# Will this change to a Trainium2 kernel pass its check?

The kernel runs 3 model parts in a row (gptneo, difft, gpt2xl) on the 8 cores of one Trainium2 chip. It is written with Tile and Bass and kept as a source tree under src/, which a build step joins into one file. The check builds it, runs it in the instruction-level simulator with the race detector on, and compares the outputs with a reference. The source before the change passes.

## The change

~~~diff
--- a/src/common/exchange.py
+++ b/src/common/exchange.py
@@ -1,42 +1,66 @@
+from contextlib import contextmanager
 from src.common.types import GROUPS
-SENT_RING = 8
+RING = 8
+IN_FLIGHT = 2
 class Exchange:
     def __init__(self, mesh, name, tiles):
         self.mesh, self.name, self.tiles, self.waited, self.arrived = mesh, name, tiles, False, {}
         ctx = mesh.ctx
-        self.ready = ctx.tc.alloc_semaphore(f"ready_{name}")
-        local, done = mesh.sent(), {}
-        with ctx.tc.tile_critical(name=f"open_{name}", done=done):
-            signal = ctx.nc.gpsimd.remote_sem_update_broadcast(self.ready, local, release=[t[:] for t in tiles], bir_kernel_barrier=GROUPS if mesh.first else None)
-            done[(local, signal.ins.local_sem_inc())] = [t[:] for t in tiles]
+        self.ready = ctx.tc.alloc_semaphore(f"ready_{name}", fresh=True)
+        with mesh.section(f"open_{name}", [t[:] for t in tiles]):
+            signal = ctx.nc.gpsimd.remote_sem_update_broadcast(self.ready, mesh.signalled, release=[t[:] for t in tiles], bir_kernel_barrier=GROUPS if mesh.first else None)
         self.all_ready = signal.ins.remote_sem_inc()
+        mesh.signals += signal.ins.local_sem_inc()
         mesh.first = False
     def _send(self, piece, send, **pattern):
-        ctx, tile = self.mesh.ctx, self.tiles[piece]
-        arrived, local, done = ctx.tc.alloc_semaphore(f"got_{self.name}_{piece}"), self.mesh.sent(), {}
-        with ctx.tc.tile_critical(name=f"send_{self.name}_{piece}", done=done):
+        mesh, tile = self.mesh, self.tiles[piece]
+        mesh.retire()
+        arrived = mesh.ctx.tc.alloc_semaphore(f"got_{self.name}_{piece}", fresh=True)
+        local = mesh.ctx.tc.alloc_semaphore(f"sent_{self.name}_{piece}")
+        with mesh.section(f"send_{self.name}_{piece}", [tile[:], send]):
             if not self.waited:
-                ctx.nc.gpsimd.wait_ge(self.ready, self.all_ready)
-            go = ctx.nc.gpsimd.remote_dma_broadcast_einops(tile[:], send, arrived, local, **pattern)
-            done[(local, go.ins.local_sem_inc())] = [tile[:], send]
+                mesh.ctx.nc.gpsimd.wait_ge(self.ready, self.all_ready)
+            go = mesh.ctx.nc.gpsimd.remote_dma_broadcast_einops(tile[:], send, arrived, local, **pattern)
         self.waited, self.arrived[piece] = True, (arrived, go.ins.remote_sem_inc())
-    def wait(self, engine, piece):
-        if piece in self.arrived:
-            (sem, count), here, tile = self.arrived.pop(piece), self.mesh.sent(), self.tiles[piece][:]
-            with self.mesh.ctx.tc.tile_critical(name=f"wait_{self.name}_{piece}", done={(here, 1): [tile]}):
-                engine.clobber_nop([engine.lower_ap(tile)])
-                engine.wait_ge(sem, count).then_inc(here, 1)
+        mesh.flying.append((mesh.phase, f"{self.name}_{piece}", local, go.ins.local_sem_inc(), send))
     def scatter(self, piece, send):
         self._send(piece, send, rearrange="R p S f -> S p R f")
     def gather(self, piece, send):
         self._send(piece, send, repeat="R p f -> S p R f")
+    def wait(self, engine, piece):
+        if piece in self.arrived:
+            (sem, count), tile = self.arrived.pop(piece), self.tiles[piece][:]
+            self.mesh.await_(engine, f"{self.name}_{piece}", sem, count, tile)
 class Mesh:
     def __init__(self, ctx):
-        self.ctx, self.first, self.count = ctx, True, 0
-        self.ring = [ctx.tc.alloc_semaphore(f"sent_{i}") for i in range(SENT_RING)]
-    def sent(self):
+        self.ctx, self.first, self.count, self.phase, self.flying = ctx, True, 0, 0, []
+        self.signals, self.signalled = 0, ctx.tc.alloc_semaphore("signalled")
+        self.ring = [ctx.tc.alloc_semaphore(f"step_{i}") for i in range(RING)]
+    def _step(self):
         self.count += 1
-        return self.ring[self.count % SENT_RING]
+        return self.ring[self.count % RING]
+    @contextmanager
+    def section(self, name, tensors):
+        step = self._step()
+        with self.ctx.tc.tile_critical(name=name, done={(step, 1): tensors}):
+            yield
+            self.ctx.nc.gpsimd.nop().then_inc(step, 1)
+    def await_(self, engine, name, sem, count, tensor):
+        step = self._step()
+        with self.ctx.tc.tile_critical(name=f"wait_{name}", done={(step, 1): [tensor]}):
+            engine.clobber_nop([engine.lower_ap(tensor)])
+            engine.wait_ge(sem, count).then_inc(step, 1)
+    def retire(self, keep=IN_FLIGHT):
+        while self.flying and (len(self.flying) > keep or self.flying[0][0] < self.phase):
+            _, name, sem, count, send = self.flying.pop(0)
+            self.await_(self.ctx.nc.gpsimd, f"sent_{name}", sem, count, send)
+    def next_phase(self):
+        self.retire(len(self.flying))
+        self.phase += 1
+    def close(self):
+        self.retire(0)
+        with self.section("close", []):
+            self.ctx.nc.gpsimd.wait_ge(self.signalled, self.signals)
     def open(self, name, tiles):
         return Exchange(self, name.replace(".", "_"), tiles)
 def gather_dram(ctx, recv, send, stream=None):
--- a/src/common/stream.py
+++ b/src/common/stream.py
@@ -3,10 +3,16 @@
 class Stream:
     def __init__(self, ctx):
         self.ctx, self.sems, self.next = ctx, [ctx.tc.alloc_semaphore(f"stream_{i}") for i in range(RING)], 0
+        self.behind = None
+    def gate(self, arrival):
+        self.behind = arrival
     def load(self, tile, pieces):
         tc, sem = self.ctx.tc, self.sems[self.next % RING]
         self.next += 1
         with tc.tile_critical(name=f"load_{self.next}", done={(sem, 16 * len(pieces)): [tile[:]]}):
+            if self.behind:
+                self.ctx.nc.sync.wait_ge(*self.behind)
+                self.behind = None
             for out, in_ in pieces:
                 self.ctx.nc.sync.dma_start(out=out, in_=in_).then_inc(sem, 16)
 class Panels:
--- a/src/common/vectors.py
+++ b/src/common/vectors.py
@@ -1,24 +1,27 @@
 from src.common.types import BF16, F32
 class Columns:
-    def __init__(self, ctx, name, vectors):
-        nc, self.at = ctx.nc, {}
+    def __init__(self, ctx, name, vectors, queue):
+        nc, self.at, self.ctx, self.name = ctx.nc, {}, ctx, name
         rows = sum(-(-v.shape[0] // 128) for _, v in vectors)
         assert rows <= 128
-        stage = ctx.work.tile([128, 128], BF16, name="vec_stage", tag="vec_stage")
-        nc.vector.memset(stage[:], 0.0)
+        stage = self.stage = ctx.arena.new(f"{name}.rows", [128, 128], BF16)
+        nc.gpsimd.memset(stage[:], 0.0)
         row = 0
         for key, v in vectors:
             full, rest = divmod(v.shape[0], 128)
             if full:
-                nc.scalar.dma_start(out=stage[row : row + full, :], in_=v[0 : full * 128].rearrange("(r c) -> r c", c=128))
+                queue.dma_start(out=stage[row : row + full, :], in_=v[0 : full * 128].rearrange("(r c) -> r c", c=128))
             if rest:
-                nc.scalar.dma_start(out=stage[row + full : row + full + 1, 0:rest], in_=v[full * 128 : full * 128 + rest].rearrange("(r c) -> r c", r=1))
+                queue.dma_start(out=stage[row + full : row + full + 1, 0:rest], in_=v[full * 128 : full * 128 + rest].rearrange("(r c) -> r c", r=1))
             self.at[key] = (row, full + bool(rest))
             row += full + bool(rest)
+        self.rows = rows
+    def turn(self):
+        ctx, rows = self.ctx, self.rows
         bank = ctx.tp()
-        nc.tensor.transpose(bank[:, 0:rows], stage[0:rows, :], ctx.arena["c.ident"][0:rows, 0:rows])
-        self.tile = ctx.arena.new(name, [128, rows], F32)
-        nc.vector.tensor_copy(out=self.tile[:], in_=bank[:, 0:rows])
+        ctx.nc.tensor.transpose(bank[:, 0:rows], self.stage[0:rows, :], ctx.arena["c.ident"][0:rows, 0:rows])
+        self.tile = ctx.arena.new(self.name, [128, rows], F32)
+        ctx.nc.vector.tensor_copy(out=self.tile[:], in_=bank[:, 0:rows])
     def __call__(self, key, k=None):
         row, n = self.at[key]
         return self.tile[:, row : row + n] if k is None else self.tile[:, row + k : row + k + 1]
--- a/src/difft/config.py
+++ b/src/difft/config.py
@@ -9,8 +9,8 @@
     return OWN * len(CHUNKS[c])
 def first_slot(c):
     return OWN if c == "a" else 0
-_AT = {"a": dict(h0="g.ub", qkv="g.db", att="g.db", o="g.db", mid="d.fa", up="d.fa", dn="d.fa", fin="d.qb"),
-       "b": dict(h0="d.fa", qkv="d.qb", att="d.ab", o="d.ab", mid="x.a", up="d.fb", dn="d.fb", fin="end")}
+_AT = {"a": dict(o1="d.fa", dn1="d.qb", mid1="d.qb", h0="g.ub", qkv="g.db", att="g.db", o="g.db", mid="d.fa", up="d.fa", dn="d.fa", fin="d.qb"),
+       "b": dict(o1="x.a", dn1="x.f", mid1="d.fb", h0="d.fa", qkv="d.qb", att="d.ab", o="d.ab", mid="x.a", up="d.fb", dn="d.fb", fin="end")}
 def _per_chunk(name, size, first, last):
     return {f"d.{name}.{c}": (size(c), _AT[c].get(first, first), _AT[c].get(last, last)) for c in CHUNKS}
 BUFFERS = {
@@ -19,6 +19,8 @@
     "d.wgu": (KD * 2 * HID * 2, "g.db", "d.fb"),
     "d.wdn": (KF * D * 2, "g.db", "d.fb"),
     "d.cols": (24 * 4, "load", "x.a"),
+    "d.cols.rows": (256, "load", "g.qb"),
+    "d.raw": (768 + 384, "load", "g.qb"),
     "d.trig": (4 * 2 * 48 * 2, "load", "d.qb"),
     "d.gh": (VE * 4, "load", "d.ab"),
     "d.cut": (4, "load", "d.ab"),
@@ -29,14 +31,14 @@
     **_per_chunk("h0n", lambda c: KD * tokens(c) * 2, "qkv", "qkv"),
     **_per_chunk("qT", lambda c: 2 * tokens(c) * 2, "qkv", "att"),
     **_per_chunk("mixT", lambda c: 2 * tokens(c) * 2, "att", "o"),
-    **_per_chunk("so", lambda c: KD * tokens(c) * 2, "o", "o"),
+    **_per_chunk("so", lambda c: KD * tokens(c) * 2, "o", "o1"),
     **_per_chunk("ro", lambda c: KD * tokens(c) * 2, "o", "mid"),
     **_per_chunk("yo", lambda c: KD * slots(c) * 2, "mid", "mid"),
     **_per_chunk("x1", lambda c: KD * slots(c) * 4, "mid", "fin"),
-    **_per_chunk("hs", lambda c: KD * slots(c) * 2, "mid", "up"),
+    **_per_chunk("hs", lambda c: KD * slots(c) * 2, "mid", "mid1"),
     **_per_chunk("hag", lambda c: KD * tokens(c) * 2, "mid", "up"),
     **_per_chunk("hid", lambda c: KF * tokens(c) * 2, "up", "dn"),
-    **_per_chunk("sd", lambda c: KD * tokens(c) * 2, "dn", "dn"),
+    **_per_chunk("sd", lambda c: KD * tokens(c) * 2, "dn", "dn1"),
     **_per_chunk("rd", lambda c: KD * tokens(c) * 2, "dn", "fin"),
     **_per_chunk("y", lambda c: KD * slots(c) * 2, "fin", "end"),
     **_per_chunk("nat", lambda c: D * 2, "fin", "end"),
--- a/src/difft/load.py
+++ b/src/difft/load.py
@@ -17,13 +17,18 @@
     w["dn"].load(ctx.stream, [(slice(0, D), ins["difft_w_mdown"])])
 def small(ctx):
     nc, ins, arena = ctx.nc, ctx.ins, ctx.arena
-    ctx.d = Columns(ctx, "d.cols", [(n, ins[f"difft_{n}"]) for n in ("g_a", "g_m")])
+    ctx.d = Columns(ctx, "d.cols", [(n, ins[f"difft_{n}"]) for n in ("g_a", "g_m")], nc.scalar)
     trig = arena.new("d.trig", [128, 2, 4, 48], BF16)
     for j, n in enumerate(("cos", "sin")):
         nc.scalar.dma_start(out=trig[:, j, :, :], in_=ins[f"difft_{n}"].rearrange("(g p) a -> p g a", p=128))
-    lam = ctx.work.tile([128, 4, 96], BF16, name="lam", tag="lam")
+    lam, raw = arena.piece("d.raw", 0, [128, 4, 96], BF16), arena.piece("d.raw", 768, [128, VE], BF16)
     nc.scalar.dma_start(out=lam[:].rearrange("p a b -> p (a b)"), in_=ins["difft_lam"].rearrange("a b -> (a b)").partition_broadcast(128))
-    prod, dots = ctx.work.tile([128, 2, 96], F32, name="lam_prod", tag="lam_prod"), ctx.tiny("lam_dots", 2)
+    nc.scalar.dma_start(out=raw[:], in_=ins["difft_g_h"][:].partition_broadcast(128))
+    ctx.d_raw = lam, raw
+def work(ctx):
+    nc, arena, (lam, raw) = ctx.nc, ctx.arena, ctx.d_raw
+    ctx.d.turn()
+    prod, dots = ctx.sums.tile([128, 2, 96], F32, name="lam_prod", tag="scaled"), ctx.tiny("lam_dots", 2)
     pairs = lam[:].rearrange("p (m two) e -> p m two e", two=2)
     nc.vector.tensor_tensor(out=prod[:], in0=pairs[:, :, 0, :], in1=pairs[:, :, 1, :], op=ALU.mult)
     nc.vector.tensor_reduce(out=dots[:], in_=prod[:], axis=AXIS.X, op=ALU.add)
@@ -31,7 +36,5 @@
     cut = arena.new("d.cut", [128, 1], F32)
     nc.vector.tensor_tensor(out=cut[:], in0=dots[:, 0:1], in1=dots[:, 1:2], op=ALU.subtract)
     nc.vector.tensor_scalar_add(out=cut[:], in0=cut[:], scalar1=LAM0)
-    raw = ctx.work.tile([128, VE], BF16, name="gh_raw", tag="gh_raw")
-    nc.scalar.dma_start(out=raw[:], in_=ins["difft_g_h"][:].partition_broadcast(128))
     nc.vector.tensor_copy(out=arena.new("d.gh", [128, VE], F32)[:], in_=raw[:])
 
--- a/src/gpt2xl/config.py
+++ b/src/gpt2xl/config.py
@@ -12,6 +12,7 @@
     "x.wup": (KD * HID * 2, "x.a", "x.f"),
     "x.wdn": (KF * D * 2, "d.fb", "x.f"),
     "x.cols": (91 * 4, "load", "end"),
+    "x.cols.rows": (256, "load", "g.qb"),
     "x.mask": (4, "load", "x.a"),
     "x.kT": (2 * B * PITCH * 2, "d.fa", "x.a"),
     "x.v": (B * 256 * 2, "d.ab", "x.a"),
--- a/src/gpt2xl/load.py
+++ b/src/gpt2xl/load.py
@@ -23,12 +23,12 @@
 def small(ctx):
     ins = ctx.ins
     own = [(n, ins[f"gpt2xl_{n}"][ctx.mine(192, QKV)]) for n in ("b_q", "b_k", "b_v")]
-    ctx.x = Columns(ctx, "x.cols", own + [(n, ins[f"gpt2xl_{n}"]) for n in ("g_a", "b_a", "b_o", "g_m", "b_m", "b_down", "b_up")])
+    ctx.x = Columns(ctx, "x.cols", own + [(n, ins[f"gpt2xl_{n}"]) for n in ("g_a", "b_a", "b_o", "g_m", "b_m", "b_down", "b_up")], ctx.nc.sync)
     counts = np.ones((8, 128, 1), np.float32)
     counts[0:7, 64:128] = 0.0
     table = ctx.nc.inline_tensor(counts, name="head_counts")
     mask = ctx.arena.new("x.mask", [128, 1], F32)
-    ctx.nc.scalar.dma_start(out=mask[:], in_=table[ctx.mine(1, 1), :, :].rearrange("r p o -> p (r o)"))
+    ctx.nc.sync.dma_start(out=mask[:], in_=table[ctx.mine(1, 1), :, :].rearrange("r p o -> p (r o)"))
 def _past(ctx, tile, name, b):
     src = ctx.ins[name][b : b + STAGE, ctx.mine(3, 4), :, :]
     ctx.stream.load(tile, [(tile[:, :, h, :], src[:, h, :, :].rearrange("b s e -> s b e")) for h in range(4)])
--- a/src/gptneo/config.py
+++ b/src/gptneo/config.py
@@ -7,8 +7,8 @@
     return 128 * len(CHUNKS[c])
 def slots(c):
     return OWN * len(CHUNKS[c])
-_AT = {"a": dict(qkv="g.qa", att="g.qb", o="g.qb", mid="g.ob", up="g.fa", dn="g.fa", fin="g.ub", next="g.db", d_mid="d.fa"),
-       "b": dict(qkv="g.qb", att="g.ob", o="g.ob", mid="g.fa", up="g.ub", dn="g.db", fin="d.fa", next="d.qb", d_mid="x.a")}
+_AT = {"a": dict(o1="g.ob", dn1="g.ub", qkv="g.qa", att="g.qb", o="g.qb", mid="g.ob", up="g.fa", dn="g.fa", fin="g.ub", next="g.db", d_mid="d.fa"),
+       "b": dict(o1="g.fa", dn1="d.fa", qkv="g.qb", att="g.ob", o="g.ob", mid="g.fa", up="g.ub", dn="g.db", fin="d.fa", next="d.qb", d_mid="x.a")}
 def _per_chunk(name, size, first, last):
     return {f"g.{name}.{c}": (size(c), _AT[c].get(first, first), _AT[c].get(last, last)) for c in CHUNKS}
 BUFFERS = {
@@ -19,25 +19,27 @@
     "g.wup": (KD * HID * 2, "load", "g.ub"),
     "g.wdn": (KF * D * 2, "load", "g.db"),
     "g.cols1": (32 * 4, "load", "load"),
+    "g.cols1.rows": (256, "load", "load"),
+    "g.cols.rows": (256, "load", "g.qb"),
     "g.cols": (72 * 4, "load", "d.fa"),
     "g.kT": (HEADS * T * 2, "g.qa", "g.ob"),
     "g.v": (5 * HEADS * E * 2, "g.qa", "g.ob"),
-    "g.xT": (KD * 80 * 4, "load", "g.fa"),
-    "g.xmean": (80 * 4, "load", "g.fa"),
-    "g.own": (D * 2, "load", "g.qa"),
+    "g.xT": (KD * 80 * 4, "g.qb", "g.fa"),
+    "g.xmean": (80 * 4, "g.qb", "g.fa"),
+    "g.own": (D * 2, "load", "g.qb"),
     "g.xn": (D * 2, "load", "g.qa"),
-    **_per_chunk("h0s", lambda c: KD * slots(c) * 2, "load", "g.qa"),
+    **_per_chunk("h0s", lambda c: KD * slots(c) * 2, "load", "g.qb"),
     **_per_chunk("h0", lambda c: KD * tokens(c) * 2, "load", "qkv"),
     **_per_chunk("qT", lambda c: HEADS * tokens(c) * 2, "qkv", "att"),
     **_per_chunk("mixT", lambda c: HEADS * tokens(c) * 2, "att", "o"),
-    **_per_chunk("so", lambda c: KD * tokens(c) * 2, "o", "o"),
+    **_per_chunk("so", lambda c: KD * tokens(c) * 2, "o", "o1"),
     **_per_chunk("ro", lambda c: KD * tokens(c) * 2, "o", "mid"),
     **_per_chunk("yo", lambda c: KD * slots(c) * 2, "mid", "mid"),
     **_per_chunk("x1", lambda c: KD * slots(c) * 4, "mid", "fin"),
     **_per_chunk("hs", lambda c: KD * slots(c) * 2, "mid", "up"),
     **_per_chunk("hag", lambda c: KD * tokens(c) * 2, "mid", "up"),
     **_per_chunk("hid", lambda c: KF * tokens(c) * 2, "up", "dn"),
-    **_per_chunk("sd", lambda c: KD * tokens(c) * 2, "dn", "dn"),
+    **_per_chunk("sd", lambda c: KD * tokens(c) * 2, "dn", "dn1"),
     **_per_chunk("rd", lambda c: KD * tokens(c) * 2, "dn", "fin"),
     **_per_chunk("y", lambda c: KD * slots(c) * 2, "fin", "d_mid"),
     **_per_chunk("nat", lambda c: D * 2, "fin", "next"),
--- a/src/gptneo/load.py
+++ b/src/gptneo/load.py
@@ -16,13 +16,14 @@
         w[name].load(ctx.stream, [(slice(0, cols), ins[src])])
     for n in ("k", "q", "v"):
         panels(n, D, HEADS * E, 8, f"gptneo_w_{n}")
+    ctx.stream.gate(ctx.h0["b"].exchange.arrived[1])
     panels("o", HEADS * E, D, 2, "gptneo_w_o")
     panels("up", D, HID, 4, "gptneo_w_up")
     panels("dn", HID, D, 2, "gptneo_w_down")
 def columns(ctx):
-    ctx.g1 = Columns(ctx, "g.cols1", [(n, ctx.ins[f"gptneo_{n}"]) for n in ("g_a", "b_a")])
+    ctx.g1 = Columns(ctx, "g.cols1", [(n, ctx.ins[f"gptneo_{n}"]) for n in ("g_a", "b_a")], ctx.nc.scalar)
 def more_columns(ctx):
-    ctx.g = Columns(ctx, "g.cols", [(n, ctx.ins[f"gptneo_{n}"]) for n in ("b_o", "g_m", "b_m", "b_down", "b_up")])
+    ctx.g = Columns(ctx, "g.cols", [(n, ctx.ins[f"gptneo_{n}"]) for n in ("b_o", "g_m", "b_m", "b_down", "b_up")], ctx.nc.scalar)
 def residual(ctx):
     nc, own = ctx.nc, ctx.arena["g.own"]
     xT = ctx.arena.new("g.xT", [128, KD, 80], F32)
--- a/src/schedule.py
+++ b/src/schedule.py
@@ -7,16 +7,20 @@
     g_load.rows(c)
     consts.make(c)
     g_load.columns(c)
+    g_load.more_columns(c)
+    d_load.small(c)
+    c.g1.turn()
+    g_qkv.layer_norm(c)
     g_load.weights(c)
-    g_qkv.layer_norm(c)
-    g_load.more_columns(c)
-    run(g_load.residual(c))
-    d_load.small(c)
     x_load.small(c)
 def g_qa(c):
     run(g_qkv.qkv(c, "a"))
 def g_qb(c):
     weave(g_qkv.qkv(c, "b"), (chain(g_attn.attention(c, "a"), g_oproj.project(c, "a")), 1, 1.2))
+    c.g.turn()
+    run(g_load.residual(c))
+    d_load.work(c)
+    c.x.turn()
 def g_ob(c):
     run(g_attn.attention(c, "b"))
     weave(g_oproj.project(c, "b"), (g_oproj.middle(c, "a"), 1, 2))
@@ -74,4 +78,6 @@
     with ctx.tc.manual_schedule():
         for _, phase in PHASES:
             phase(ctx)
+            ctx.mesh.next_phase()
+        ctx.mesh.close()
 
~~~

## Review

The change reworks the semaphores of the exchanges, moves vector staging into arena buffers and delays the turns of columns. Which files make up src/, so that the placement, the semaphores and the callers can be followed?

~~~text
$ wc -l src/*
    1 src/NAME
  206 src/build.py
   50 src/common/arena.py
   17 src/common/consts.py
   34 src/common/ctx.py
   17 src/common/evac.py
   46 src/common/exchange.py
   29 src/common/matmul.py
   60 src/common/norm.py
   18 src/common/order.py
   15 src/common/output.py
   16 src/common/rsqrt.py
   44 src/common/shared.py
   18 src/common/softmax.py
   34 src/common/stream.py
    6 src/common/transpose.py
    8 src/common/types.py
   24 src/common/vectors.py
   40 src/difft/attn.py
   49 src/difft/config.py
   25 src/difft/ffn.py
   10 src/difft/finish.py
   36 src/difft/load.py
   21 src/difft/oproj.py
   43 src/difft/qkv.py
   43 src/gpt2xl/attn.py
   40 src/gpt2xl/config.py
   32 src/gpt2xl/ffn.py
   50 src/gpt2xl/load.py
   40 src/gpt2xl/oproj.py
   42 src/gpt2xl/qkv.py
   36 src/gptneo/attn.py
   51 src/gptneo/config.py
   18 src/gptneo/ffn.py
   16 src/gptneo/finish.py
   34 src/gptneo/load.py
   24 src/gptneo/oproj.py
   47 src/gptneo/qkv.py
   16 src/main.py
   76 src/schedule.py
 1432 total
~~~

The listing shows 40 files and a total, with src/common/arena.py at 50 lines and src/schedule.py at 76 lines. How does src/common/arena.py place the buffers, and what does it do with the first and last phase of each?

~~~text
$ cat -n src/common/arena.py | sed -n '1,50p'
1	import random
2	from src.common.types import size_of
3	LINE = 64
4	def _place(names, spans):
5	    placed, offsets = [], {}
6	    for name in names:
7	        size, lo, hi = spans[name]
8	        spot = 0
9	        for start, end in sorted((o, o + n) for o, n, a, b in placed if a <= hi and lo <= b):
10	            if spot + size <= start:
11	                break
12	            spot = max(spot, end)
13	        placed.append((spot, size, lo, hi))
14	        offsets[name] = spot
15	    return offsets, max(o + n for o, n, _, _ in placed)
16	def pack(buffers, order, tries=60):
17	    at, spans = {s: n for n, s in enumerate(order)}, {}
18	    for name, (size, first, last) in buffers.items():
19	        spans[name] = (-(-size // LINE) * LINE, at[first], at[last])
20	        assert at[first] <= at[last], name
21	    need = max(sum(n for n, lo, hi in spans.values() if lo <= s <= hi) for s in range(len(order)))
22	    draw, names = random.Random(1), sorted(spans, key=lambda b: (-spans[b][0], b))
23	    best = _place(names, spans)
24	    for _ in range(tries):
25	        if best[1] > need:
26	            noise = {b: spans[b][0] * (spans[b][2] - spans[b][1] + 1) ** draw.uniform(0, 1) * draw.uniform(0.5, 1.5) for b in names}
27	            best = min(best, _place(sorted(names, key=lambda b: -noise[b]), spans), key=lambda r: r[1])
28	    return best
29	class Arena:
30	    def __init__(self, pool, buffers, order):
31	        self.pool, self.buffers, self.tiles = pool, buffers, {}
32	        self.offsets, self.used = pack(buffers, order)
33	    def new(self, name, shape, dtype):
34	        free = size_of(dtype)
35	        for n in shape[1:]:
36	            free *= n
37	        assert free <= self.buffers[name][0], (name, free, self.buffers[name])
38	        assert name not in self.tiles, name
39	        self.tiles[name] = self.pool.tile(list(shape), dtype, name=name.replace(".", "_"), offset=self.offsets[name])
40	        return self.tiles[name]
41	    def piece(self, name, at, shape, dtype):
42	        free = size_of(dtype)
43	        for n in shape[1:]:
44	            free *= n
45	        assert at + free <= self.buffers[name][0], (name, at, free)
46	        key = f"{name}.{at}"
47	        self.tiles[key] = self.pool.tile(list(shape), dtype, name=key.replace(".", "_"), offset=self.offsets[name] + at)
48	        return self.tiles[key]
49	    def __getitem__(self, name):
50	        return self.tiles[name]
~~~

The listing gave src/schedule.py as 76 lines, the file where the change moves the loads and turns. In what order do the phases run before the change, and which phase names exist?

~~~text
$ cat -n src/schedule.py | sed -n '1,76p'
1	from src.common import consts
2	from src.common.order import chain, run, weave
3	from src.difft import attn as d_attn, ffn as d_ffn, finish as d_finish, load as d_load, oproj as d_oproj, qkv as d_qkv
4	from src.gpt2xl import attn as x_attn, ffn as x_ffn, load as x_load, oproj as x_oproj, qkv as x_qkv
5	from src.gptneo import attn as g_attn, ffn as g_ffn, finish as g_finish, load as g_load, oproj as g_oproj, qkv as g_qkv
6	def start(c):
7	    g_load.rows(c)
8	    consts.make(c)
9	    g_load.columns(c)
10	    g_load.weights(c)
11	    g_qkv.layer_norm(c)
12	    g_load.more_columns(c)
13	    run(g_load.residual(c))
14	    d_load.small(c)
15	    x_load.small(c)
16	def g_qa(c):
17	    run(g_qkv.qkv(c, "a"))
18	def g_qb(c):
19	    weave(g_qkv.qkv(c, "b"), (chain(g_attn.attention(c, "a"), g_oproj.project(c, "a")), 1, 1.2))
20	def g_ob(c):
21	    run(g_attn.attention(c, "b"))
22	    weave(g_oproj.project(c, "b"), (g_oproj.middle(c, "a"), 1, 2))
23	def g_fa(c):
24	    weave(chain(g_ffn.up(c, "a"), g_ffn.down(c, "a")), (g_oproj.middle(c, "b"), 10, 3))
25	def g_ub(c):
26	    d_load.weights1(c)
27	    weave(g_ffn.up(c, "b"), (g_finish.finish(c, "a"), 6, 2))
28	def g_db(c):
29	    d_load.weights2(c)
30	    weave(g_ffn.down(c, "b"), (chain(d_qkv.qkv(c, "a"), d_attn.attention(c, "a"), d_oproj.project(c, "a")), 1, 1.2))
31	def d_fa(c):
32	    weave(x_load.keys(c), (d_oproj.middle(c, "a"), 3, 3))
33	    weave(chain(d_ffn.up(c, "a"), d_ffn.down(c, "a")), (g_finish.finish(c, "b"), 8, 3))
34	def d_qb(c):
35	    x_load.weights1(c)
36	    weave(d_qkv.qkv(c, "b"), (x_first(c), 3, 1))
37	def x_first(c):
38	    yield from d_finish.finish(c, "a")
39	    yield from x_qkv.first_norm(c)
40	    yield True
41	    yield from d_finish.out(c, "a")
42	def d_ab(c):
43	    x_load.values(c)
44	    weave(chain(d_attn.attention(c, "b"), d_oproj.project(c, "b")), (x_qkv.qkv(c), 1, 0.5))
45	def x_a(c):
46	    x_load.weights2(c)
47	    weave(chain(x_attn.attention(c), x_oproj.project(c)), (d_oproj.middle(c, "b"), 9, 3))
48	def d_fb(c):
49	    x_load.weights3(c)
50	    weave(chain(d_ffn.up(c, "b"), d_ffn.down(c, "b")), (x_oproj.middle(c), 4, 3))
51	def x_f(c):
52	    run(x_ffn.up(c), x_ffn.down(c))
53	def end(c):
54	    run(d_finish.finish(c, "b"), d_finish.out(c, "b"))
55	    x_ffn.finish(c)
56	PHASES = [
57	    ("load", lambda c: start(c)),
58	    ("g.qa", lambda c: g_qa(c)),
59	    ("g.qb", lambda c: g_qb(c)),
60	    ("g.ob", lambda c: g_ob(c)),
61	    ("g.fa", lambda c: g_fa(c)),
62	    ("g.ub", lambda c: g_ub(c)),
63	    ("g.db", lambda c: g_db(c)),
64	    ("d.fa", lambda c: d_fa(c)),
65	    ("d.qb", lambda c: d_qb(c)),
66	    ("d.ab", lambda c: d_ab(c)),
67	    ("x.a", lambda c: x_a(c)),
68	    ("d.fb", lambda c: d_fb(c)),
69	    ("x.f", lambda c: x_f(c)),
70	    ("end", lambda c: end(c)),
71	]
72	ORDER = [name for name, _ in PHASES]
73	def trace(ctx):
74	    with ctx.tc.manual_schedule():
75	        for _, phase in PHASES:
76	            phase(ctx)
~~~

The lines of src/common/arena.py show buffers sharing bytes when their phase spans do not meet, and src/schedule.py shows 14 phases from load to end. How does src/common/exchange.py send, wait and count today?

~~~text
$ cat -n src/common/exchange.py | sed -n '1,46p'
1	from src.common.types import GROUPS
2	SENT_RING = 8
3	class Exchange:
4	    def __init__(self, mesh, name, tiles):
5	        self.mesh, self.name, self.tiles, self.waited, self.arrived = mesh, name, tiles, False, {}
6	        ctx = mesh.ctx
7	        self.ready = ctx.tc.alloc_semaphore(f"ready_{name}")
8	        local, done = mesh.sent(), {}
9	        with ctx.tc.tile_critical(name=f"open_{name}", done=done):
10	            signal = ctx.nc.gpsimd.remote_sem_update_broadcast(self.ready, local, release=[t[:] for t in tiles], bir_kernel_barrier=GROUPS if mesh.first else None)
11	            done[(local, signal.ins.local_sem_inc())] = [t[:] for t in tiles]
12	        self.all_ready = signal.ins.remote_sem_inc()
13	        mesh.first = False
14	    def _send(self, piece, send, **pattern):
15	        ctx, tile = self.mesh.ctx, self.tiles[piece]
16	        arrived, local, done = ctx.tc.alloc_semaphore(f"got_{self.name}_{piece}"), self.mesh.sent(), {}
17	        with ctx.tc.tile_critical(name=f"send_{self.name}_{piece}", done=done):
18	            if not self.waited:
19	                ctx.nc.gpsimd.wait_ge(self.ready, self.all_ready)
20	            go = ctx.nc.gpsimd.remote_dma_broadcast_einops(tile[:], send, arrived, local, **pattern)
21	            done[(local, go.ins.local_sem_inc())] = [tile[:], send]
22	        self.waited, self.arrived[piece] = True, (arrived, go.ins.remote_sem_inc())
23	    def wait(self, engine, piece):
24	        if piece in self.arrived:
25	            (sem, count), here, tile = self.arrived.pop(piece), self.mesh.sent(), self.tiles[piece][:]
26	            with self.mesh.ctx.tc.tile_critical(name=f"wait_{self.name}_{piece}", done={(here, 1): [tile]}):
27	                engine.clobber_nop([engine.lower_ap(tile)])
28	                engine.wait_ge(sem, count).then_inc(here, 1)
29	    def scatter(self, piece, send):
30	        self._send(piece, send, rearrange="R p S f -> S p R f")
31	    def gather(self, piece, send):
32	        self._send(piece, send, repeat="R p f -> S p R f")
33	class Mesh:
34	    def __init__(self, ctx):
35	        self.ctx, self.first, self.count = ctx, True, 0
36	        self.ring = [ctx.tc.alloc_semaphore(f"sent_{i}") for i in range(SENT_RING)]
37	    def sent(self):
38	        self.count += 1
39	        return self.ring[self.count % SENT_RING]
40	    def open(self, name, tiles):
41	        return Exchange(self, name.replace(".", "_"), tiles)
42	def gather_dram(ctx, recv, send, stream=None):
43	    with ctx.tc.collective(replica_groups=GROUPS, shared_outs=[recv], sems=1, stream=stream) as cc:
44	        (arrived,) = cc.sems
45	        count = cc.remote_dma_broadcast_einops(recv, send, remote_sem=arrived, repeat="R p f -> S R p f")
46	        cc.wait_inc(arrived, count, acquire=[recv])
~~~

The phases and the placement rule are known from src/schedule.py and src/common/arena.py. How does src/common/shared.py open, scatter, gather and wait, and in which pieces?

~~~text
$ cat -n src/common/shared.py | sed -n '1,44p'
1	from src.common.types import ALU, AXIS, BF16
2	def _tiles(ctx, name, shape, pieces):
3	    size = 2
4	    for s in shape:
5	        size *= s
6	    return [ctx.arena.piece(name, p * size, [128, *shape], BF16) for p in range(pieces)]
7	class Gathered:
8	    def __init__(self, ctx, send, recv, k, n, pieces):
9	        self.ctx, self.pieces, self.per, self.n = ctx, pieces, k // pieces, n
10	        self.mine = _tiles(ctx, send, (self.per, n), pieces)
11	        self.all = _tiles(ctx, recv, (8, self.per * n), pieces)
12	        self.exchange = ctx.mesh.open(recv, self.all)
13	    def own(self, p):
14	        return self.mine[p]
15	    def span(self, p):
16	        return p * self.per, (p + 1) * self.per
17	    def send(self, p):
18	        self.exchange.gather(p, self.mine[p][:].rearrange("p k n -> p (k n)"))
19	    def received(self, p):
20	        self.exchange.wait(self.ctx.nc.vector, p)
21	        return self.all[p][:].rearrange("p r (k n) -> p r k n", n=self.n)
22	    def __call__(self, k):
23	        self.exchange.wait(self.ctx.nc.tensor, k // self.per)
24	        return self.all[k // self.per][:].rearrange("p r (k n) -> p r k n", n=self.n)[:, :, k % self.per, :]
25	class Summed:
26	    def __init__(self, ctx, send, recv, k, n, pieces):
27	        self.ctx, self.pieces, self.per, self.n = ctx, pieces, k // pieces, n
28	        self.parts = _tiles(ctx, send, (8, self.per, n), pieces)
29	        self.all = _tiles(ctx, recv, (8, self.per * n), pieces)
30	        self.exchange = ctx.mesh.open(recv, self.all)
31	    def out(self, d):
32	        return self.parts[d // self.per][:, :, d % self.per, :]
33	    def filled(self, d):
34	        if d % self.per == self.per - 1:
35	            p = d // self.per
36	            self.exchange.scatter(p, self.parts[p][:].rearrange("p s d n -> p s (d n)"))
37	    def sums(self, y):
38	        for p in range(self.pieces):
39	            out = y[:, p * self.per : (p + 1) * self.per, :].rearrange("p k n -> p (k n)")
40	            self.exchange.wait(self.ctx.nc.vector, p)
41	            with self.ctx.nc.allow_low_precision(reason="sums of eight, rounded once"):
42	                self.ctx.nc.vector.tensor_reduce(out=out, in_=self.all[p][:].rearrange("p r f -> p f r"), axis=AXIS.X, op=ALU.add)
43	            if p < self.pieces - 1:
44	                yield True
~~~

The change makes phase order and h0 handling in src/gptneo/qkv.py matter, since layer_norm now runs before the weights. What does layer_norm read and write there, and on which engines?

~~~text
$ cat -n src/gptneo/qkv.py | sed -n '1,47p'
1	from src.common.evac import evac
2	from src.common.matmul import weights_still
3	from src.common.norm import spread
4	from src.common.rsqrt import rsqrt
5	from src.common.shared import Gathered
6	from src.common.transpose import turn
7	from src.common.types import ALU, BF16, F32
8	from src.gptneo.config import CHUNKS, D, E, EPS, HEADS, KD, OWN, SCALE, T, slots, tokens
9	def layer_norm(ctx):
10	    nc, a = ctx.nc, ctx.arena
11	    ctx.h0 = {c: Gathered(ctx, f"g.h0s.{c}", f"g.h0.{c}", KD, slots(c), 2) for c in CHUNKS}
12	    x, xn = a["g.own"], a.new("g.xn", [80, D], BF16)
13	    stats, mv, var = (t[0:80, :] for t in (ctx.tiny("bn", 24), ctx.tiny("mv", 2), ctx.tiny("ln_var")))
14	    for j in range(4):
15	        nc.vector.bn_stats(out=stats[:, 6 * j : 6 * j + 6], in_=x[:, 512 * j : 512 * j + 512])
16	    nc.vector.bn_aggr(out=mv, in_=stats.rearrange("p (j s) -> p j s", j=4))
17	    nc.vector.tensor_scalar_add(out=var, in0=mv[:, 1:2], scalar1=EPS)
18	    nc.vector.tensor_scalar(out=xn[:], in0=x[:], scalar1=mv[:, 0:1], scalar2=rsqrt(ctx, var), op0=ALU.subtract, op1=ALU.mult)
19	    banks = [turn(ctx, [xn[:, (k + j) * 128 : (k + j + 1) * 128] for j in range(8)], 80, 128) for k in range(0, KD, 8)]
20	    for c in CHUNKS:
21	        n, s0 = slots(c), CHUNKS[c][0] * OWN
22	        for piece, bank in enumerate(banks):
23	            k, part = 8 * piece, ctx.sums.tile([128, 8, n], F32, name="ln_part", tag="centred")
24	            nc.vector.tensor_tensor(out=part[:], in0=bank[:, :, s0 : s0 + n], in1=spread(ctx.g1("g_a")[:, k : k + 8], n), op=ALU.mult)
25	            nc.vector.tensor_tensor(out=ctx.h0[c].own(piece)[:], in0=part[:], in1=spread(ctx.g1("b_a")[:, k : k + 8], n), op=ALU.add)
26	            ctx.h0[c].send(piece)
27	def qkv(ctx, c):
28	    a, n, g = ctx.arena, tokens(c), len(CHUNKS[c])
29	    t0 = CHUNKS[c][0] * 128
30	    if c == "a":
31	        a.new("g.kT", [128, HEADS, T], BF16)
32	        a.new("g.v", [128, 5, HEADS * E], BF16)
33	    qT = a.new(f"g.qT.{c}", [128, HEADS, n], BF16)
34	    def done(m, bank):
35	        what, h = m
36	        view = bank.rearrange("p (r g i) -> p r g i", r=8, g=g)
37	        if what == "v":
38	            vT = ctx.work.tile([128, n], BF16, name="vT", tag="vT")
39	            out = vT[:]
40	        else:
41	            out = a["g.kT"][:, h, t0 : t0 + n] if what == "k" else qT[:, h, :]
42	        evac(ctx, out.rearrange("p (g r i) -> p r g i", r=8, g=g), view, scale=SCALE if what == "q" else None)
43	        if what == "v":
44	            rows = turn(ctx, [vT[:, j * 128 : (j + 1) * 128] for j in range(g)], 128, 128)
45	            evac(ctx, a["g.v"][:, CHUNKS[c][0] : CHUNKS[c][0] + g, h * E : (h + 1) * E], rows)
46	    outs = [((what, h), 128) for what, h in (("k", 0), ("q", 0), ("k", 1), ("q", 1), ("v", 0), ("v", 1))]
47	    yield from weights_still(ctx, outs, range(KD), lambda k, m: ctx.gw[m[0]](k)[:, m[1] * E : (m[1] + 1) * E], ctx.h0[c], n, done, lead=2, pieces=2)
~~~

The phase start in src/schedule.py calls rows, columns, weights, more_columns and residual. What do these read and write in src/gptneo/load.py, and which tiles does residual need?

~~~text
$ cat -n src/gptneo/load.py | sed -n '1,34p'
1	from src.common.norm import mean_f32
2	from src.common.stream import Panels
3	from src.common.transpose import turn
4	from src.common.types import BF16, F32
5	from src.common.vectors import Columns
6	from src.gptneo.config import D, E, HEADS, HID, KD
7	def rows(ctx):
8	    own = ctx.arena.new("g.own", [80, D], BF16)
9	    x = ctx.ins["gptneo_x"].rearrange("(g r i) d -> g r i d", g=5, r=8)
10	    ctx.stream.load(own, [(own[g * 16 : g * 16 + 16, :], x[g, ctx.mine(1, 1), :, :].rearrange("r i d -> (r i) d")) for g in range(5)])
11	def weights(ctx):
12	    ins, w = ctx.ins, {}
13	    ctx.gw = w
14	    def panels(name, rows, cols, per, src):
15	        w[name] = Panels(ctx, f"g.w{name}", rows, cols, per, BF16)
16	        w[name].load(ctx.stream, [(slice(0, cols), ins[src])])
17	    for n in ("k", "q", "v"):
18	        panels(n, D, HEADS * E, 8, f"gptneo_w_{n}")
19	    panels("o", HEADS * E, D, 2, "gptneo_w_o")
20	    panels("up", D, HID, 4, "gptneo_w_up")
21	    panels("dn", HID, D, 2, "gptneo_w_down")
22	def columns(ctx):
23	    ctx.g1 = Columns(ctx, "g.cols1", [(n, ctx.ins[f"gptneo_{n}"]) for n in ("g_a", "b_a")])
24	def more_columns(ctx):
25	    ctx.g = Columns(ctx, "g.cols", [(n, ctx.ins[f"gptneo_{n}"]) for n in ("b_o", "g_m", "b_m", "b_down", "b_up")])
26	def residual(ctx):
27	    nc, own = ctx.nc, ctx.arena["g.own"]
28	    xT = ctx.arena.new("g.xT", [128, KD, 80], F32)
29	    for k in range(0, KD, 8):
30	        bank = turn(ctx, [own[:, (k + j) * 128 : (k + j + 1) * 128] for j in range(8)], 80, 128)
31	        b_o = ctx.g("b_o")[:, k : k + 8].unsqueeze(2).broadcast_to([128, 8, 80])
32	        nc.vector.tensor_add(out=xT[:, k : k + 8, :], in0=bank, in1=b_o)
33	        yield True
34	    mean_f32(ctx, ctx.arena.new("g.xmean", [128, 80], F32)[:], xT[:], D, 80)
~~~

The change shifts spans such as g.xT, g.own and g.h0s. What spans and sizes does src/gptneo/config.py hold for every buffer before the change?

~~~text
$ cat -n src/gptneo/config.py | sed -n '1,51p'
1	T, D, HEADS, E, HID = 640, 2048, 2, 128, 1024
2	KD, KF = D // 128, HID // 128
3	EPS, SCALE = 1e-5, 0.0884
4	CHUNKS = {"a": (0, 1), "b": (2, 3, 4)}
5	OWN = 16
6	def tokens(c):
7	    return 128 * len(CHUNKS[c])
8	def slots(c):
9	    return OWN * len(CHUNKS[c])
10	_AT = {"a": dict(qkv="g.qa", att="g.qb", o="g.qb", mid="g.ob", up="g.fa", dn="g.fa", fin="g.ub", next="g.db", d_mid="d.fa"),
11	       "b": dict(qkv="g.qb", att="g.ob", o="g.ob", mid="g.fa", up="g.ub", dn="g.db", fin="d.fa", next="d.qb", d_mid="x.a")}
12	def _per_chunk(name, size, first, last):
13	    return {f"g.{name}.{c}": (size(c), _AT[c].get(first, first), _AT[c].get(last, last)) for c in CHUNKS}
14	BUFFERS = {
15	    "g.wq": (KD * HEADS * E * 2, "load", "g.qb"),
16	    "g.wk": (KD * HEADS * E * 2, "load", "g.qb"),
17	    "g.wv": (KD * HEADS * E * 2, "load", "g.qb"),
18	    "g.wo": (HEADS * D * 2, "load", "g.ob"),
19	    "g.wup": (KD * HID * 2, "load", "g.ub"),
20	    "g.wdn": (KF * D * 2, "load", "g.db"),
21	    "g.cols1": (32 * 4, "load", "load"),
22	    "g.cols": (72 * 4, "load", "d.fa"),
23	    "g.kT": (HEADS * T * 2, "g.qa", "g.ob"),
24	    "g.v": (5 * HEADS * E * 2, "g.qa", "g.ob"),
25	    "g.xT": (KD * 80 * 4, "load", "g.fa"),
26	    "g.xmean": (80 * 4, "load", "g.fa"),
27	    "g.own": (D * 2, "load", "g.qa"),
28	    "g.xn": (D * 2, "load", "g.qa"),
29	    **_per_chunk("h0s", lambda c: KD * slots(c) * 2, "load", "g.qa"),
30	    **_per_chunk("h0", lambda c: KD * tokens(c) * 2, "load", "qkv"),
31	    **_per_chunk("qT", lambda c: HEADS * tokens(c) * 2, "qkv", "att"),
32	    **_per_chunk("mixT", lambda c: HEADS * tokens(c) * 2, "att", "o"),
33	    **_per_chunk("so", lambda c: KD * tokens(c) * 2, "o", "o"),
34	    **_per_chunk("ro", lambda c: KD * tokens(c) * 2, "o", "mid"),
35	    **_per_chunk("yo", lambda c: KD * slots(c) * 2, "mid", "mid"),
36	    **_per_chunk("x1", lambda c: KD * slots(c) * 4, "mid", "fin"),
37	    **_per_chunk("hs", lambda c: KD * slots(c) * 2, "mid", "up"),
38	    **_per_chunk("hag", lambda c: KD * tokens(c) * 2, "mid", "up"),
39	    **_per_chunk("hid", lambda c: KF * tokens(c) * 2, "up", "dn"),
40	    **_per_chunk("sd", lambda c: KD * tokens(c) * 2, "dn", "dn"),
41	    **_per_chunk("rd", lambda c: KD * tokens(c) * 2, "dn", "fin"),
42	    **_per_chunk("y", lambda c: KD * slots(c) * 2, "fin", "d_mid"),
43	    **_per_chunk("nat", lambda c: D * 2, "fin", "next"),
44	}
45	_ALL = ("core_a", "core_b", "hbm")
46	SHARDS = {
47	    **{f"gptneo_w_{n}": (None, _ALL) for n in ("q", "k", "v", "up")},
48	    "gptneo_w_o": (_ALL, None),
49	    "gptneo_w_down": (_ALL, None),
50	    "gptneo_b_up": (_ALL,),
51	}
~~~

The gptneo spans in src/gptneo/config.py were shown, with hs reaching up and so reaching o; in gptneo the change makes the spans of h0s, so and sd one phase longer, such as to g.qb for h0s, and leaves hs as it was. Hazards to settle: semaphore reuse, send memory reused before retire, and space. What spans does src/difft/config.py hold for the tiles h0s, so, hs and sd, which are sent?

~~~text
$ cat -n src/difft/config.py | sed -n '1,49p'
1	T, D, HID, E, VE = 512, 1536, 512, 96, 192
2	KD, KF = D // 128, HID // 128
3	EPS, SCALE, OUT_SCALE, LAM0 = 1e-5, 0.102062073, 0.4, 0.6
4	CHUNKS = {"a": (0,), "b": (1, 2, 3)}
5	OWN = 16
6	def tokens(c):
7	    return 128 * len(CHUNKS[c])
8	def slots(c):
9	    return OWN * len(CHUNKS[c])
10	def first_slot(c):
11	    return OWN if c == "a" else 0
12	_AT = {"a": dict(h0="g.ub", qkv="g.db", att="g.db", o="g.db", mid="d.fa", up="d.fa", dn="d.fa", fin="d.qb"),
13	       "b": dict(h0="d.fa", qkv="d.qb", att="d.ab", o="d.ab", mid="x.a", up="d.fb", dn="d.fb", fin="end")}
14	def _per_chunk(name, size, first, last):
15	    return {f"d.{name}.{c}": (size(c), _AT[c].get(first, first), _AT[c].get(last, last)) for c in CHUNKS}
16	BUFFERS = {
17	    "d.wqkv": (KD * 576 * 2, "g.ub", "d.qb"),
18	    "d.wo": (2 * D * 2, "g.ub", "d.ab"),
19	    "d.wgu": (KD * 2 * HID * 2, "g.db", "d.fb"),
20	    "d.wdn": (KF * D * 2, "g.db", "d.fb"),
21	    "d.cols": (24 * 4, "load", "x.a"),
22	    "d.trig": (4 * 2 * 48 * 2, "load", "d.qb"),
23	    "d.gh": (VE * 4, "load", "d.ab"),
24	    "d.cut": (4, "load", "d.ab"),
25	    "d.kT": (2 * T * 2, "g.db", "d.ab"),
26	    "d.v": (4 * VE * 2, "g.db", "d.ab"),
27	    **_per_chunk("h0s", lambda c: KD * slots(c) * 2, "h0", "qkv"),
28	    **_per_chunk("h0", lambda c: KD * tokens(c) * 2, "h0", "qkv"),
29	    **_per_chunk("h0n", lambda c: KD * tokens(c) * 2, "qkv", "qkv"),
30	    **_per_chunk("qT", lambda c: 2 * tokens(c) * 2, "qkv", "att"),
31	    **_per_chunk("mixT", lambda c: 2 * tokens(c) * 2, "att", "o"),
32	    **_per_chunk("so", lambda c: KD * tokens(c) * 2, "o", "o"),
33	    **_per_chunk("ro", lambda c: KD * tokens(c) * 2, "o", "mid"),
34	    **_per_chunk("yo", lambda c: KD * slots(c) * 2, "mid", "mid"),
35	    **_per_chunk("x1", lambda c: KD * slots(c) * 4, "mid", "fin"),
36	    **_per_chunk("hs", lambda c: KD * slots(c) * 2, "mid", "up"),
37	    **_per_chunk("hag", lambda c: KD * tokens(c) * 2, "mid", "up"),
38	    **_per_chunk("hid", lambda c: KF * tokens(c) * 2, "up", "dn"),
39	    **_per_chunk("sd", lambda c: KD * tokens(c) * 2, "dn", "dn"),
40	    **_per_chunk("rd", lambda c: KD * tokens(c) * 2, "dn", "fin"),
41	    **_per_chunk("y", lambda c: KD * slots(c) * 2, "fin", "end"),
42	    **_per_chunk("nat", lambda c: D * 2, "fin", "end"),
43	}
44	_ALL = ("core_a", "core_b", "hbm")
45	SHARDS = {
46	    **{f"difft_w_{n}": (None, _ALL) for n in ("q", "k", "v", "mgate", "mup")},
47	    "difft_w_o": (_ALL, None),
48	    "difft_w_mdown": (_ALL, None),
49	}
~~~

The exchange code in src/common/exchange.py was shown, but the gpt2xl spans were not. In which phases do the gpt2xl buffers in src/gpt2xl/config.py end?

~~~text
$ cat -n src/gpt2xl/config.py | sed -n '1,40p'
1	B, D, E, PAST, HID, QKV = 48, 1600, 64, 128, 800, 256
2	KD, KF = -(-D // 128), -(-HID // 128)
3	EPS, SCALE = 1e-5, 0.125
4	KEYS, PITCH = PAST + 1, PAST + 2
5	GROUP, ZPITCH = 16, 16 * 34
6	STAGE = 8
7	OWN, OWNERS = 8, 6
8	SLOTS = KD * OWN
9	BUFFERS = {
10	    "x.wqkv": (KD * 3 * QKV * 2, "d.qb", "d.ab"),
11	    "x.wo": (2 * D * 2, "d.qb", "x.a"),
12	    "x.wup": (KD * HID * 2, "x.a", "x.f"),
13	    "x.wdn": (KF * D * 2, "d.fb", "x.f"),
14	    "x.cols": (91 * 4, "load", "end"),
15	    "x.mask": (4, "load", "x.a"),
16	    "x.kT": (2 * B * PITCH * 2, "d.fa", "x.a"),
17	    "x.v": (B * 256 * 2, "d.ab", "x.a"),
18	    "x.qz": (6 * ZPITCH * 2, "d.fa", "x.a"),
19	    "x.x3": (SLOTS * 2, "d.qb", "d.ab"),
20	    "x.hs": (SLOTS * 2, "d.qb", "d.ab"),
21	    "x.h": (8 * SLOTS * 2, "d.qb", "d.ab"),
22	    "x.x3b": (SLOTS * 4, "d.qb", "d.fb"),
23	    "x.mean": (OWN * 4, "d.qb", "d.fb"),
24	    "x.qT": (2 * B * 4, "d.ab", "x.a"),
25	    "x.vT": (2 * B * 4, "d.ab", "x.a"),
26	    "x.mixT": (2 * B * 2, "x.a", "x.a"),
27	    "x.so": (8 * SLOTS * 2, "x.a", "d.fb"),
28	    "x.ro": (8 * SLOTS * 2, "x.a", "d.fb"),
29	    "x.yo": (SLOTS * 2, "d.fb", "d.fb"),
30	    "x.x1": (SLOTS * 4, "d.fb", "end"),
31	    "x.hs2": (SLOTS * 2, "d.fb", "x.f"),
32	    "x.h2": (8 * SLOTS * 2, "d.fb", "x.f"),
33	    "x.hid": (KF * B * 2, "x.f", "x.f"),
34	    "x.sd": (8 * SLOTS * 2, "x.f", "end"),
35	    "x.rd": (8 * SLOTS * 2, "x.f", "end"),
36	    "x.y": (SLOTS * 2, "end", "end"),
37	    "x.rows": (D * 2, "end", "end"),
38	}
39	_ALL = ("core_a", "core_b", "hbm")
40	SHARDS = {"gpt2xl_w_up": (None, _ALL), "gpt2xl_b_up": (_ALL,), "gpt2xl_w_down": (_ALL, None)}
~~~

After the change, the spans of h0s, so, hs, sd and the gpt2xl tiles x.hs, x.so, x.hs2 and x.sd reach at least one phase beyond the send. The new section and await_ rely on remote_dma_broadcast_einops, wait_ge and clobber_nop as used in src/common/exchange.py. Which pages of docs describe tile_critical, done, the remote DMA and the local semaphore, so that completion rules can be read?

~~~text
$ grep -rnE 'tile_critical|remote_dma_broadcast|local_sem|clobber_nop|remote_sem_update|release=' docs
(library or docs, not printed)
~~~

The docs search pointed to 02-tile.md at lines 118 to 180; what does a section with done= wait for and hand on?

~~~text
$ cat -n docs/trainium-docs/programming-models/02-tile.md | sed -n '116,186p'
(library or docs, not printed)
~~~

The order, span and semaphore lines that were read close the ordering hazards; placement total and semaphore ids stay open.

## Verdict

1. Sends formerly listed the tile and its source at the local count in done. Now a Pool nop meets the listed step; the source is released by await_, which waits for sent_ and lists the source again.
2. retire leaves a send of phase P open at most until the end of P+1. Spans fit: h0s to g.qb, so to o1, sd to dn1, difft hs to mid1; gptneo hs already ends at up, difft h0s at qkv, x.hs at d.ab, x.so at d.fb, x.hs2 at x.f, x.sd at end. No reuse precedes retire.
3. A received tile is still guarded by wait on got_; open still names its tiles in release.
4. Each sent_ serves one send; signalled is met only at its total in close; the ring follows trace order.
5. gate waits on sync for h0 b piece 1, whose send is traced before it; the rows load precedes it, so no cycle is seen.
6. g.own lasts through g.qb for residual; xT starts there, where residual writes it and mean_f32 reads it; the stages last to their turns.
7. Space: four work tags go; the packing result and the number of semaphore ids were not read and stay open. These weigh most, but likely fit. The kernel likely passes.

Forecast: passes.

## The check

~~~text
tile_stack_gptneo_difft_gpt2xl.py: 38 modules, 1313 lines
Relative error of output 0 in the simulator: 4.373e-03
Relative error of output 1 in the simulator: 6.222e-03
Relative error of output 2 in the simulator: 7.378e-03
1 passed
~~~

## What the pass rests on

The run passed with relative errors up to 7.378e-03, so no placement or semaphore id was short. The local completion of sends is now waited for in retire. What do the sources in lib/concourse say of open sends at the end of a kernel and of a missing wait on local_sem?

~~~text
$ grep -rnE 'open_sends|SemaphoreRace|still in flight at|never waited|open send' lib/concourse
(library or docs, not printed)
~~~

The printed source of exchange.py is the one before the change. Which lines of the changed src/common/exchange.py hold retire, await_ and their calls?

~~~text
$ grep -rnE 'retire|await_|signalled|next_phase|flying|wait_ge' src
src/schedule.py:81:            ctx.mesh.next_phase()
src/common/stream.py:14:                self.ctx.nc.sync.wait_ge(*self.behind)
src/common/exchange.py:11:            signal = ctx.nc.gpsimd.remote_sem_update_broadcast(self.ready, mesh.signalled, release=[t[:] for t in tiles], bir_kernel_barrier=GROUPS if mesh.first else None)
src/common/exchange.py:17:        mesh.retire()
src/common/exchange.py:22:                mesh.ctx.nc.gpsimd.wait_ge(self.ready, self.all_ready)
src/common/exchange.py:25:        mesh.flying.append((mesh.phase, f"{self.name}_{piece}", local, go.ins.local_sem_inc(), send))
src/common/exchange.py:33:            self.mesh.await_(engine, f"{self.name}_{piece}", sem, count, tile)
src/common/exchange.py:36:        self.ctx, self.first, self.count, self.phase, self.flying = ctx, True, 0, 0, []
src/common/exchange.py:37:        self.signals, self.signalled = 0, ctx.tc.alloc_semaphore("signalled")
src/common/exchange.py:48:    def await_(self, engine, name, sem, count, tensor):
src/common/exchange.py:52:            engine.wait_ge(sem, count).then_inc(step, 1)
src/common/exchange.py:53:    def retire(self, keep=IN_FLIGHT):
src/common/exchange.py:54:        while self.flying and (len(self.flying) > keep or self.flying[0][0] < self.phase):
src/common/exchange.py:55:            _, name, sem, count, send = self.flying.pop(0)
src/common/exchange.py:56:            self.await_(self.ctx.nc.gpsimd, f"sent_{name}", sem, count, send)
src/common/exchange.py:57:    def next_phase(self):
src/common/exchange.py:58:        self.retire(len(self.flying))
src/common/exchange.py:61:        self.retire(0)
src/common/exchange.py:63:            self.ctx.nc.gpsimd.wait_ge(self.signalled, self.signals)
~~~

The lines show that retire is called from _send, next_phase and close, and that line 56 of src/common/exchange.py is its one await_ on a sent_ count. The open_sends hits did not show a rule for a missing local wait at the end. Does the run report an unordered access once line 56 is gone?

Line 56 of src/common/exchange.py waits on gpsimd for the sent_ count, and the clobber in await_ ties the send tile to that wait. The send section is finished at its nop, which runs while the remote DMA may still read the tile. Without line 56 nothing local orders a later tile on the same arena bytes behind that read, and sent_ also has no wait before the context clears it. The kernel should fail with a race, unless arrivals from other cores order the reuse.

~~~diff
--- a/src/common/exchange.py
+++ b/src/common/exchange.py
@@ -53,7 +53,6 @@
     def retire(self, keep=IN_FLIGHT):
         while self.flying and (len(self.flying) > keep or self.flying[0][0] < self.phase):
             _, name, sem, count, send = self.flying.pop(0)
-            self.await_(self.ctx.nc.gpsimd, f"sent_{name}", sem, count, send)
     def next_phase(self):
         self.retire(len(self.flying))
         self.phase += 1
~~~

The build likely succeeds and the race detector likely stops the run with a RaceCondition between a remote DMA's read of a send tile and a later write on the same arena bytes.

~~~text
tile_stack_gptneo_difft_gpt2xl.py: 38 modules, 1312 lines
E   concourse.bass_interp.WorkerRaceCondition: Worker process crashed during simulation: 1 (exit code 1), 2 (exit code 1), 3 (exit code 1), 4 (exit code 1), 5 (exit code 1), 6 (exit code 1), 7 (exit code 1), 8 (exit code 1)
E   Worker 1 raised bass_rust.RaceCondition: Single-core race (core 0)
E   WRITE(d_wo_0_1606) without proper synchronization with prior op READ(g_so_b_6144_970) that updates sent_g_ro_b_1 to 16, but this WRITE only waited on sent_g_ro_b_1 >= 0. The prior op reads the source of core 0's remote-DMA group 12: 7 of 8 directions arrived; core 0 semaphore 153: arrival value 2, this WRITE is ordered after 16; core 3 semaphore 153: arrival value 16, this WRITE is ordered after 0; core 7 semaphore 153: arrival value 14, this WRITE is ordered after 0; core 6 semaphore 153: arrival value 14, this WRITE is ordered after 0; core 4 semaphore 153: arrival value 14, this WRITE is ordered after 0; core 5 semaphore 153: arrival value 14, this WRITE is ordered after 0; core 2 semaphore 153: arrival value 14, this WRITE is ordered after 0 (semaphore values counted in increments since the start of the program). The current op is SDMA packets on HWDGE queue of SP (qSPDynamicHW) engines 0,1,2,3,4,5,6,7,8,9,10,11,12,13,14,15 (#44 on engine 0).
E   Prior Instruction I-1097 :  PL RemoteDMABroadcastHostgenTriggerAnt wait:S[Activation_88]>=49 out=[dt.bfloat16@g_ro_b_6144_972_set:[[3072, 128], [1, 3072]]] in=[dt.bfloat16@g_so_b_6144_970_set:[[3072, 128], [1, 3072]]] contiguous_bytes=768 remote_sem=153 remote_sem_name=got_g_ro_b_1 local_sem_update=SyncUpdate(sync_type='semaphore', id=154, ant_name='sent_g_ro_b_1', update_mode='sem-add-imm', update_value=16, update_reg=None) src_stride_d=768 src_stride_i=262144 src_stride_j=0 dst_stride_s=768 dst_stride_i=262144 dst_stride_j=0 dim_i=128 dim_j=1 dst_shared=False cce=0 cce_dtype=0 replica_group_size=8 port_peer_only=False  layer=timed_kernel
E   Current Instruction I-1609 :  SP DMACopy wait:S[PE_88]>=697 out=[dt.bfloat16@d_wo_0_1606_set:[[3072, 96], [1536, 2], [1, 1536]]] in=[dt.bfloat16@difft_w_o_set:[[1536, 96], [147456, 2], [1, 1536]]] queue=qSPDynamicHW mode=Copy oob_is_err=True cce_op=AluOpType.bypass single_packet=False ant_dge_precooked=True  update:S[stream_18]+=16 layer=timed_kernel
E   Prior READ AP: PhysicalAccessPattern(ap=[[3072, 128], [1, 384]], offset=768, dtype=dt.bfloat16, dynamic_ap_info=None, memref='g_so_b_6144_970', memsetref='g_so_b_6144_970_set', shape_register=None, bass_ap=None)
E   Current WRITE AP: PhysicalAccessPattern(ap=[[3072, 96], [1536, 2], [1, 1536]], offset=0, dtype=dt.bfloat16, dynamic_ap_info=None, memref='d_wo_0_1606', memsetref='d_wo_0_1606_set', shape_register=None, bass_ap=None)
E   Shadow view of prior READ:607
E   Shadow view of current WRITE:1004
E   Prior Instruction Traceback:
E     File "test_sim_stack_gptneo_difft_gpt2xl.py", line 1161, in test_tile_stack_gptneo_difft_gpt2xl
E       _rtest()
E     File "test_sim_stack_gptneo_difft_gpt2xl.py", line 867, in test_tile_stack_gptneo_difft_gpt2xl
E       _ret = tile_stack_gptneo_difft_gpt2xl_kernel(tc, ins, outs)
E     File "src/main.py:16, in tile_stack_gptneo_difft_gpt2xl_kernel
E       schedule__trace(ctx)
E     File "src/schedule.py:80, in schedule__trace
E       phase(ctx)
E     File "src/schedule.py:64, in <lambda>
E       ("g.ob", lambda c: schedule__g_ob(c)),
E     File "src/schedule.py:26, in schedule__g_ob
E       common_order__weave(gptneo_oproj__project(c, "b"), (gptneo_oproj__middle(c, "a"), 1, 2))
E     File "src/common/order.py:8, in common_order__weave
E       for unit, _ in enumerate(main, 1):
E     File "src/gptneo/oproj.py:14, in gptneo_oproj__project
E       yield from common_matmul__weights_still(ctx, [(d, 128) for d in range(gptneo_config__KD)], range(gptneo_config__HEADS), lambda h, d: ctx.gw["o"](h)[:, d * 128 : (d + 1) * 128], lambda h: mixT[:, h, :], n, done)
E     File "src/common/matmul.py:17, in common_matmul__weights_still
E       done(m, bank[0:rows, 0:n])
E     File "src/gptneo/oproj.py:13, in done
E       sums.filled(d)
E     File "src/common/shared.py:36, in filled
E       self.exchange.scatter(p, self.parts[p][:].rearrange("p s d n -> p s (d n)"))
E     File "src/common/exchange.py:27, in scatter
E       self._send(piece, send, rearrange="R p S f -> S p R f")
E     File "src/common/exchange.py:23, in _send
E       go = mesh.ctx.nc.gpsimd.remote_dma_broadcast_einops(tile[:], send, arrived, local, **pattern)
E     File "concourse/bass.py", line 830, in remote_dma_broadcast_einops
E   Current Instruction Traceback:
E     File "test_sim_stack_gptneo_difft_gpt2xl.py", line 1161, in test_tile_stack_gptneo_difft_gpt2xl
...
E     File "src/common/stream.py:17, in load
E       self.ctx.nc.sync.dma_start(out=out, in_=in_).then_inc(sem, 16)
E   caused by RuntimeError: in instruction I-1609: OpDebugInfo(OpDebugInfoData { op_name: None, tensorizer_id: None, filename: Some("tile_stack_gptneo_difft_gpt2xl.py"), lineno: Some(150), bass_funcname: Some("common_stream__Stream.load"), kernel_name: Some("test_tile_stack_gptneo_difft_gpt2xl:timed_kernel"), 
E   (The other workers' errors are in this exception's `raised`, and on stderr.)
1 failed
~~~

## Why

In the changed src/common/exchange.py a send's section lists its tiles at a step that a Pool nop meets, not at the send's own local count. retire later calls await_, which names the source tile in a clobber_nop, waits on gpsimd for the sent_ count and lists the source in done. With that call the check passed. With it deleted, the run stopped with a RaceCondition: the SP load of d_wo_0 writes bytes that the remote DMA of g_so_b reads, ordered only after sent_g_ro_b_1 >= 0, where the send adds 16. The runs do not separate the parts of await_, nor isolate the longer spans, gate or close.

In these runs, reuse of a send's source bytes held where its local count was tied to the tile, by done before the change or by await_ after it, and a reuse raced where that tie was removed.

Read before the verdict: src/common/arena.py:1-50, src/schedule.py:1-76, src/common/exchange.py:1-46, src/common/shared.py:1-44, src/gptneo/qkv.py:1-47, src/gptneo/load.py:1-34, src/gptneo/config.py:1-51, src/difft/config.py:1-49, src/gpt2xl/config.py:1-40, docs/trainium-docs/programming-models/02-tile.md:116-186.
